# Will this change to a Trainium2 kernel pass its check?

The kernel runs 3 model parts in a row (fnetb, mingru, cerebras) on the 8 cores of one Trainium2 chip. It is written with Tile and Bass and kept as a source tree under src/, which a build step joins into one file. The check builds it, runs it in the instruction-level simulator with the race detector on, and compares the outputs with a reference. The source before the change passes.

## The change

~~~diff
--- a/src/common/exchange.py
+++ b/src/common/exchange.py
@@ -69,7 +69,7 @@
     def fan_out(self, arrived, *pieces, await_=()):
         G, transfer = self.core.POOL, self.transfer
         def send(arm, rank):
-            to = range(rank, 8, 2) if rank < 2 else ()
+            to = range(rank % 2, 8, 2) if rank >= 6 else ()
             return sum(transfer(arm, r, arrived, theirs, mine(r), share_out) for theirs, mine in pieces for r in to)
         def landed(rank):
             for tick in await_:
--- a/src/common/held.py
+++ b/src/common/held.py
@@ -13,6 +13,6 @@
     return held(eng, half * 128, 128), held(eng, (1 - half) * 128, 128)
 class Late:
     def __init__(self, eng, rank):
-        late = (rank + 6) // 8
+        late = (6 + 2 * (rank % 2) - rank + 6) // 8
         self.count, self.column = held(eng, late * 16, 16), held(eng, late * 128, 128)
 
--- a/src/plan.py
+++ b/src/plan.py
@@ -29,7 +29,7 @@
     deep, shallow = (lambda: core.stream.keep(DEEP)), (lambda: core.stream.keep(DEPTH))
     rows += [*gates[1:3], shallow, *gates[3:], *keys(2, 4), *y, *o, *keys(4, 7), deep, *gated[:2], *early(0, 2), *keys(7, 10), *gated[2:], shallow]
     rows += [*keys(10, 14), *gated_down, deep, *early(2, 8), shallow, *keys(14, 16), *later(8, 12), ("block sent",), *heads[:2], ("rows sent",)]
-    rows += [*heads[2:], *later(12, 16), *dense[:7]]
-    rows += [("mixed",), lambda: core.stream.cut_at(SHORT), *dense[7:9], ("summed",), lambda: core.stream.cut_at(RUN), *dense[9:]]
+    rows += [*heads[2:], *later(12, 16), *dense[:6]]
+    rows += [("mixed",), lambda: core.stream.cut_at(SHORT), *dense[6:8], ("summed",), lambda: core.stream.cut_at(RUN), *dense[8:]]
     core.stream.list(rows)
 
--- a/src/schedule.py
+++ b/src/schedule.py
@@ -138,19 +138,19 @@
     rows = c.mem["rows"]
     a, d = sums.copy(c, 0, rows, [n for _, n in summed])
     c.gated = counts
+    wait(c.POOL, *c.links.ends.now)
     wait(c.POOL, *c.links.cast.now)
     wait(c.POOL, c.act, a)
     wait(c.POOL, c.dve, d)
     row_in, stat_in = c.mem["row_in"], c.mem["stat_in"][:, 0:4]
     own, other = (lambda t: lambda r: t[64 * (r % 2) : 64 * (r % 2) + 64]), (lambda t: lambda r: t[64 - 64 * (r % 2) : 128 - 64 * (r % 2)])
-    c.links.fan_out(c.links.rows, (row_in[0:64], own(rows[:])))
-    c.marks["rows sent"] = c.pool, c.links.fan_out(c.links.others, (row_in[64:128], other(rows[:])))
+    c.marks["rows sent"] = c.pool, c.links.fan_out(c.links.rows, (row_in[0:64], own(rows[:])))
     c.stream.pump()
     counted = norm.stats(c, [rows[:, 0:384], rows[:, 384:768]], cerebras.EPS, True, [(c.act, a), (c.dve, d)], quick=True)
     wait(c.POOL, *counted[1])
     stat = c.mem["stat"][:, 0:4]
     c.links.fan_out(c.links.stats, (stat_in[0:64], own(stat)))
-    v = c.links.fan_out(c.links.others, (stat_in[64:128], other(stat)), await_=(c.links.rows, c.links.stats))
+    v = c.links.fan_out(c.links.others, (row_in[64:128], other(rows[:])), (stat_in[64:128], other(stat)), await_=(c.links.rows, c.links.stats))
     c.holds(c.pool, *c.names("rows", "row_in", "stat", "stat_in"))
     c.holds(c.dve, rows)
     return v
~~~

## Review

The change alters fan_out's senders, the Late rank formula, the plan's row order and the Pool waits in schedule.py. How does src/common/exchange.py define transfer, the arms by rank, the landed waits and the semaphores of its links?

~~~text
$ cat -n src/common/exchange.py | sed -n '1,80p'
1	from concourse.libnrt import PhysicalAddress
2	from concourse.replica_groups import get_dma_mask_from_physical, logical_to_physical_core_id
3	from src.common.tick import Tick, wait
4	ARMS = 128
5	def route(arm, rank):
6	    there = PhysicalAddress.from_phys(logical_to_physical_core_id(arm.logical - arm.logical % 8 + rank))
7	    return dict(pid=there.pnc, routing_id=there.rid, dma_engine_mask=get_dma_mask_from_physical(arm.pa.phys, there.phys))
8	def engines(to):
9	    return bin(to["dma_engine_mask"]).count("1")
10	def share_out(arm, rank):
11	    to, narrow = route(arm, rank), min(route(arm, r)["dma_engine_mask"] for r in range(8))
12	    if to["dma_engine_mask"] != narrow:
13	        to["dma_engine_mask"] &= ~narrow
14	    assert engines(to) == 8, to
15	    return to
16	class Links:
17	    def __init__(self, core):
18	        tick = lambda name: Tick(core.tc, name, fresh=True)
19	        self.core = core
20	        self.sent, self.lent, self.cast, self.read = (tick(n) for n in ("sent", "lent", "cast", "read"))
21	        self.pair, self.shared = ([tick(f"{n}{e}") for e in range(k)] for n, k in (("pair", 5), ("shared", 3)))
22	        self.ends, self.mix, self.x = (tick(n) for n in ("ends_in", "mix_in", "x_in"))
23	        self.shares = tick("shares_in")
24	        self.rows, self.stats, self.slices = (tick(n) for n in ("rows_in", "stats_in", "slices_in"))
25	        self.others, self.keys, self.news = (tick(n) for n in ("others_in", "keys_in", "news_in"))
26	        self.hello = tick("hello")
27	        self.root = [tick(f"root{i}") for i in range(3)]
28	        self.reads = dict.fromkeys(range(8), 0)
29	        self.waited = dict.fromkeys(range(8), 0)
30	    def to_pair(self, arrived, read, theirs, mine):
31	        c = self.core
32	        for arm in c.POOL.switch_core_id(n=ARMS):
33	            c.POOL.remote_dma(theirs, mine, arrived.sem, read.sem, **route(arm, arm.logical % 8 ^ 1))
34	        arrived.arrives(16)
35	        read.arrives(16)
36	        return c.pool.by(c.POOL.nop())
37	    def gather(self, arrived, theirs, mine, settle=True, pattern="R p f -> S p R f"):
38	        c, G = self.core, self.core.POOL
39	        G.remote_dma_broadcast_einops(theirs, mine, arrived.sem, self.cast.sem, repeat=pattern)
40	        self.cast.arrives(G.remote_dma_broadcast_local_sem_inc)
41	        arrived.arrives(16)
42	        if settle:
43	            wait(G, *self.cast.now)
44	        c.pool.by(G.nop())
45	    def deal(self, arrived, theirs, mine):
46	        c, G = self.core, self.core.POOL
47	        G.remote_dma_broadcast_einops(theirs, mine, arrived.sem, self.cast.sem, rearrange="R p (S f) -> S p R f")
48	        self.cast.arrives(G.remote_dma_broadcast_local_sem_inc)
49	        arrived.arrives(16)
50	        wait(G, *self.cast.now)
51	        c.pool.by(G.nop())
52	    def arms(self, send, landed=None, settle=True):
53	        c, after = self.core, dict(self.reads)
54	        for arm in c.POOL.switch_core_id(n=ARMS):
55	            rank = arm.logical % 8
56	            after[rank] = self.reads[rank] + send(arm, rank)
57	            if landed:
58	                if settle and after[rank] > self.waited[rank]:
59	                    c.POOL.wait_ge(self.read.sem, after[rank])
60	                landed(rank)
61	        self.reads = after
62	        if landed and settle:
63	            self.waited = dict(after)
64	        return c.pool.by(c.POOL.nop())
65	    def transfer(self, arm, rank, arrived, theirs, mine, by=route):
66	        to = by(arm, rank)
67	        self.core.POOL.remote_dma(theirs, mine, arrived.sem, self.read.sem, **to)
68	        return engines(to)
69	    def fan_out(self, arrived, *pieces, await_=()):
70	        G, transfer = self.core.POOL, self.transfer
71	        def send(arm, rank):
72	            to = range(rank, 8, 2) if rank < 2 else ()
73	            return sum(transfer(arm, r, arrived, theirs, mine(r), share_out) for theirs, mine in pieces for r in to)
74	        def landed(rank):
75	            for tick in await_:
76	                G.wait_ge(tick.sem, 8)
77	        arrived.arrives(8 * len(pieces))
78	        return self.arms(send, landed if await_ else None, settle=False)
79	    def put_in_order(self, arrived, theirs, mine):
80	        send = lambda arm, rank: sum(self.transfer(arm, rank, arrived, theirs(rank % 2 ^ i), mine(rank, i)) for i in (0, 1))
~~~

Lines 69-78 show that fan_out sends from ranks 0 and 1 to their own parity, counts 8 per piece on the arrived tick, and that landed waits for 8 on each await_ tick. The change adds a Pool wait on ends and joins the two others sends into one fan_out call in src/schedule.py, and the lines of src/common/exchange.py seen so far do not show what runs around them. What does the function at line 138 do before and after the sends, and who waits for the others tick?

~~~text
$ cat -n src/schedule.py | sed -n '80,159p'
80	        flipped = flip(c, xt, [(c.dve, d), (c.act, a)], c.mem["rows"], c.mem["ident"], gain, bias)
81	    else:
82	        flipped = flip(c, xt, [(c.dve, norm.diagonal(c, counted)), (c.act, c.kept)], keep, c.mem["diag"], gain)
83	    preload(c, function)
84	    warm(c, 12)
85	    return sums.share(c, e, xt, flipped)
86	def gates_part(c):
87	    mem = c.mem
88	    summed = sums.receive(c, 1)
89	    c.stream.pump()
90	    c.keys.flip("a")
91	    kept = finish.rows(c, norm.stats(c, norm.halves(c), fnetb.EPS, True, summed, quick=True))
92	    c.keys.flip("aaaaaa")
93	    counted = finish.mean_square(c, kept, mingru.EPS)
94	    c.keys.flip("a")
95	    warm(c, 26)
96	    flipped = flip(c, mem["xt1"], [(c.dve, norm.diagonal(c, counted))], mem["keep"], mem["diag"], mingru.GAIN)
97	    c.keys.flip("dddd")
98	    ready = sums.share(c, 1, mem["xt1"], flipped)
99	    send_rows(c, 0, lambda r: mem["keep"][:])
100	    c.holds(c.dve, mem["keep"])
101	    c.holds(c.act, mem["keep"])
102	    preload(c, F.Sigmoid)
103	    gates.forget_and_feed(c, mem["xt1"], 0, ready[0])
104	    begun = sides.begin(c, mem["xt1"])
105	    gates.forget_and_feed(c, mem["xt1"], 1, ready[1])
106	    joined = carry.join(c, scan.ends(c))
107	    sided = sides.end(c, mem["xt1"], begun)
108	    carry.exchange(c, joined)
109	    c.stream.pump()
110	    c.late = Late(c.ACT, c.rank_on_act)
111	    prepared = trail.prepare(c, sided)
112	    c.keys.flip("aaaaaaaa")
113	    received = carry.receive(c)
114	    c.keys.flip("aaaaa")
115	    counts = trail.trail(c, carry.combine(c, received), prepared)
116	    c.stream.pump()
117	    product = lambda s: out.product(c, s, "go", 6, lambda f: (c.dve, counts[s, f]), "out_bias")
118	    sums.send(c, 2, product(1))
119	    preload(c, F.Sqrt)
120	    product(0)
121	def gated_part(c):
122	    mem = c.mem
123	    c.keys.flip("adada")
124	    summed = sums.receive(c, 2)
125	    c.stream.pump()
126	    wait(c.ACT, *c.rows_sent)
127	    ready = turn_over(c, 2, summed, mingru.EPS, False, mem["xt0"], mingru.MLP_GAIN, keep=mem["keep"], idle=16, function=F.Silu)
128	    counts = gated.up(c, mem["xt0"], ready)
129	    preload(c, F.Sqrt)
130	    c.stream.pump()
131	    sums.send(c, 3, blocks.product(c, 0, counts), s=0)
132	    c.marks["block sent"] = c.sum_sent
133	    c.stream.pump()
134	    c.keys.flip("adadadada")
135	    return counts
136	def hand_over(c, counts):
137	    summed = sums.receive(c, 3)
138	    rows = c.mem["rows"]
139	    a, d = sums.copy(c, 0, rows, [n for _, n in summed])
140	    c.gated = counts
141	    wait(c.POOL, *c.links.cast.now)
142	    wait(c.POOL, c.act, a)
143	    wait(c.POOL, c.dve, d)
144	    row_in, stat_in = c.mem["row_in"], c.mem["stat_in"][:, 0:4]
145	    own, other = (lambda t: lambda r: t[64 * (r % 2) : 64 * (r % 2) + 64]), (lambda t: lambda r: t[64 - 64 * (r % 2) : 128 - 64 * (r % 2)])
146	    c.links.fan_out(c.links.rows, (row_in[0:64], own(rows[:])))
147	    c.marks["rows sent"] = c.pool, c.links.fan_out(c.links.others, (row_in[64:128], other(rows[:])))
148	    c.stream.pump()
149	    counted = norm.stats(c, [rows[:, 0:384], rows[:, 384:768]], cerebras.EPS, True, [(c.act, a), (c.dve, d)], quick=True)
150	    wait(c.POOL, *counted[1])
151	    stat = c.mem["stat"][:, 0:4]
152	    c.links.fan_out(c.links.stats, (stat_in[0:64], own(stat)))
153	    v = c.links.fan_out(c.links.others, (stat_in[64:128], other(stat)), await_=(c.links.rows, c.links.stats))
154	    c.holds(c.pool, *c.names("rows", "row_in", "stat", "stat_in"))
155	    c.holds(c.dve, rows)
156	    return v
157	def residual(c):
158	    x_slice, row_in = c.mem["x_slice"], c.mem["row_in"]
159	    wait(c.POOL, *c.links.others.now)
~~~

Lines 136-159 show that others.now was waited for at line 159 by residual. The Late formula and the others count are hazards. Which lines use late, rank_on_act, Late and held?

~~~text
$ grep -rnE '\blate\b|rank_on|\bLate\b|held\b|\.rank\b|% 2 \^|fan_out' src
src/schedule.py:9:from src.common.held import Late, Places, slots
src/schedule.py:45:    c.slots = [slots(c.DVE, c.rank_on_dve), slots(c.ACT, c.rank_on_act)]
src/schedule.py:46:    c.places = Places(c.DVE, c.rank_on_dve)
src/schedule.py:110:    c.late = Late(c.ACT, c.rank_on_act)
src/schedule.py:146:    c.links.fan_out(c.links.rows, (row_in[0:64], own(rows[:])))
src/schedule.py:147:    c.marks["rows sent"] = c.pool, c.links.fan_out(c.links.others, (row_in[64:128], other(rows[:])))
src/schedule.py:152:    c.links.fan_out(c.links.stats, (stat_in[0:64], own(stat)))
src/schedule.py:153:    v = c.links.fan_out(c.links.others, (stat_in[64:128], other(stat)), await_=(c.links.rows, c.links.stats))
src/common/core.py:26:        self.held = {}
src/common/core.py:31:        self.held.update({(id(t), tick.name): (tick, tick.n, t) for t in tensors})
src/common/core.py:41:        self.done, c.held = {}, {}
src/common/core.py:46:        for tick, n, t in c.held.values():
src/common/held.py:1:def held(eng, value, most):
src/common/held.py:8:        self.first = {n: held(eng, half * n, n) for n in (6, 12)}
src/common/held.py:9:        self.second = {n: held(eng, (1 - half) * n, n) for n in (6, 12)}
src/common/held.py:10:        self.entering = held(eng, half * 24 + rank // 2, 27)
src/common/held.py:13:    return held(eng, half * 128, 128), held(eng, (1 - half) * 128, 128)
src/common/held.py:14:class Late:
src/common/held.py:16:        late = (rank + 6) // 8
src/common/held.py:17:        self.count, self.column = held(eng, late * 16, 16), held(eng, late * 128, 128)
src/common/exchange.py:69:    def fan_out(self, arrived, *pieces, await_=()):
src/common/exchange.py:80:        send = lambda arm, rank: sum(self.transfer(arm, rank, arrived, theirs(rank % 2 ^ i), mine(rank, i)) for i in (0, 1))
src/fnetb/tables.py:5:    c.rank_on_act, c.rank_on_dve = c.ACT.partition_id(), c.DVE.partition_id()
src/fnetb/tables.py:15:        c.table[2 + n].by(c.ACT.dma_start(out=mem["x_cols"][:, k, :], in_=x[:, k, bass.ds(c.rank_on_act % 2 * 384, 384)]), 16)
src/fnetb/tables.py:17:    c.table[6].by(c.ACT.dma_start(out=mem["x_rows"][:], in_=ins["fnetb_x"][bass.ds(c.rank_on_act * 128, 128), :]), 16)
src/mingru/carry.py:33:    c.ACT.wait_ge(c.links.ends.sem, c.late.count)
src/mingru/carry.py:34:    steps = mem["steps_t"][:].rearrange("p s f -> p (s f)")[:, bass.ds(c.late.column, 128)]
~~~

The grep shows that the late count and column feed src/mingru/carry.py lines 33-34, with a wait on ends of late times 16. How does carry exchange the ends?

~~~text
$ cat -n src/mingru/carry.py | sed -n '1,75p'
1	from concourse import bass, mybir
2	from src.common.tick import wait
3	A = mybir.AluOpType
4	def in_order(core, tile, width):
5	    flat, places = tile[:].rearrange("p s c -> p (s c)"), core.places
6	    return flat[:, bass.ds(places.first[width], width)], flat[:, bass.ds(places.second[width], width)]
7	def join(core, v):
8	    c, V, step = core, core.DVE, core.mem["step"]
9	    first, second = in_order(c, c.mem["last"], 12)
10	    two = lambda ap: ap.rearrange("p (k f) -> p k f", k=2)
11	    wait(V, c.dve, v)
12	    v = c.dve.by(V.tensor_tensor(two(step[:]), two(first), second[:, 6:12].unsqueeze(1).broadcast_to([128, 2, 6]), op=A.mult))
13	    wait(V, c.dve, v)
14	    v = c.dve.by(V.tensor_tensor(step[:, 0:6], step[:, 0:6], second[:, 0:6], op=A.add))
15	    c.holds(c.dve, step, c.mem["last"])
16	    return v
17	def exchange(core, v):
18	    c, mem, bank = core, core.mem, core.bank[0]
19	    wait(c.PE, c.dve, v)
20	    w = c.pe.by(c.PE.transpose(bank[0:12, 0:128], mem["step"][:], mem["ident32"][:]))
21	    wait(c.DVE, c.pe, w)
22	    v = c.dve.by(c.DVE.tensor_copy(mem["step_t"][:], bank[0:12, 0:128]))
23	    c.DVE.memset(mem["joined"][:], 0.0)
24	    c.cleared = c.dve.by(c.DVE.memset(mem["steps_t"][:, 0, :], 0.0))
25	    wait(c.POOL, c.dve, v)
26	    c.links.gather(c.links.ends, mem["steps_t"][:, 1, :], mem["step_t"][:], False, "R p f -> S (R p) f")
27	    c.holds(c.pe, *c.names("step", "ident32"), bank)
28	    c.holds(c.dve, mem["step_t"])
29	    c.holds(c.pool, mem["step_t"])
30	def receive(core):
31	    c, mem, bank = core, core.mem, core.bank[0]
32	    wait(c.ACT, c.dve, c.cleared)
33	    c.ACT.wait_ge(c.links.ends.sem, c.late.count)
34	    steps = mem["steps_t"][:].rearrange("p s f -> p (s f)")[:, bass.ds(c.late.column, 128)]
35	    wait(c.PE, c.act, c.act.by(c.ACT.copy(mem["picked"][:], steps)))
36	    v = c.pe.by(c.PE.transpose(bank[:, 0:96], mem["picked"][:], mem["ident32"][0:96, 0:96]))
37	    c.holds(c.pe, mem["picked"], mem["ident32"], bank)
38	    c.holds(c.act, mem["steps_t"], mem["picked"])
39	    c.holds(c.dve, mem["steps_t"])
40	    return v
41	def combine(core, received):
42	    c, V, out, joined = core, core.DVE, core.mem["carries"], core.mem["joined"]
43	    steps = c.bank[0][:, 0:72].rearrange("p (g h k) -> p h k g", g=3, h=2)
44	    wait(V, c.pe, received)
45	    for k in (0, 1):
46	        to = joined[:, k, :].rearrange("p (h f g) -> p h f g", h=2, g=4)[:, :, :, 1:4]
47	        v = c.dve.by(V.tensor_copy(to, steps[:, :, 6 * k : 6 * k + 6]))
48	    wait(V, c.dve, v)
49	    v = c.dve.by(V.tensor_tensor_scan(out[:], joined[:, 1, :], joined[:, 0, :], 0.0, op0=A.mult, op1=A.add))
50	    wait(V, c.dve, v)
51	    entering = out[:, bass.ds(c.places.entering, 6, step=4)]
52	    first, second = in_order(c, c.mem["carry"], 6)
53	    ends, _ = in_order(c, c.mem["last"], 12)
54	    V.tensor_copy(first, entering)
55	    v = c.dve.by(V.tensor_tensor(second, entering, ends[:, 6:12], op=A.mult))
56	    wait(V, c.dve, v)
57	    v = c.dve.by(V.tensor_tensor(second, second, ends[:, 0:6], op=A.add))
58	    c.holds(c.dve, out, joined, *c.names("carry", "last"), c.bank[0])
59	    return v
~~~

Lines 33-57 show that ACT waits for late times 16 on ends, picks 128 columns of steps_t from late.column, and combine scans groups, taking the carry at places.entering. What are half, entering and held's bounds in src/common/held.py, and which ranks may hold late 0?

~~~text
$ cat -n src/common/held.py | sed -n '1,20p'
1	def held(eng, value, most):
2	    reg = eng.alloc_register()
3	    eng.reg_mov(reg, value)
4	    return eng.snap(reg, donate=True).with_bounds(min_val=0, max_val=most)
5	class Places:
6	    def __init__(self, eng, rank):
7	        half = rank % 2
8	        self.first = {n: held(eng, half * n, n) for n in (6, 12)}
9	        self.second = {n: held(eng, (1 - half) * n, n) for n in (6, 12)}
10	        self.entering = held(eng, half * 24 + rank // 2, 27)
11	def slots(eng, rank):
12	    half = rank % 2
13	    return held(eng, half * 128, 128), held(eng, (1 - half) * 128, 128)
14	class Late:
15	    def __init__(self, eng, rank):
16	        late = (rank + 6) // 8
17	        self.count, self.column = held(eng, late * 16, 16), held(eng, late * 128, 128)
~~~

src/common/held.py line 16 gives late 0 to ranks 0 and 1; the changed formula gives late 0 to 6 and 7, whose entering group is 3, so zero carries are one hazard. What does the reference compute, and which rows do its later stages take?

~~~text
$ grep -rnE . reference.py
1:"""3 layers in a row; each one after the first takes a block of the output before it, and every output is returned.
2:1. FNet-base on 1024 positions.
3:2. minGRU-style block on 1024 positions.
4:3. One Cerebras-GPT-590M layer, one new token for each of 128 sequences with a cache of 128.
5:"""
6:import jax
7:import jax.numpy as jnp
9:kernel_name = "stack_fnetb_mingru_cerebras"
12:def _draw(key, shape, scale, shift):
13:    return (shift + scale * jax.random.normal(key, shape, jnp.float32)).astype(jnp.bfloat16)
16:def setup_inputs():
17:    ks = jax.random.split(jax.random.key(0), 44)
18:    return {
19:        "fnetb_x": _draw(ks[0], (1024, 768), 1.0, 0.0),
20:        "fnetb_g_a0": _draw(ks[1], (768,), 0.1, 1.0),
21:        "fnetb_b_a0": _draw(ks[2], (768,), 0.1, 0.0),
22:        "fnetb_w_m0up": _draw(ks[3], (768, 3072), 0.036084, 0.0),
23:        "fnetb_b_m0up": _draw(ks[4], (3072,), 0.1, 0.0),
24:        "fnetb_w_m0down": _draw(ks[5], (3072, 768), 0.018042, 0.0),
25:        "fnetb_b_m0down": _draw(ks[6], (768,), 0.1, 0.0),
26:        "fnetb_g_b0": _draw(ks[7], (768,), 0.1, 1.0),
27:        "fnetb_b_b0": _draw(ks[8], (768,), 0.1, 0.0),
28:        "fnetb_cos_t": (jnp.cos(6.283185307 / 1024 * ((jnp.arange(1024)[:, None] * jnp.arange(1024)[None, :]) % 1024).astype(jnp.float32)) * 0.03125).astype(jnp.bfloat16),
29:        "fnetb_sin_t": (jnp.sin(6.283185307 / 1024 * ((jnp.arange(1024)[:, None] * jnp.arange(1024)[None, :]) % 1024).astype(jnp.float32)) * 0.03125).astype(jnp.bfloat16),
30:        "fnetb_cos_d": (jnp.cos(6.283185307 / 768 * ((jnp.arange(768)[:, None] * jnp.arange(768)[None, :]) % 768).astype(jnp.float32)) * 0.036084).astype(jnp.bfloat16),
31:        "fnetb_sin_d": (jnp.sin(6.283185307 / 768 * ((jnp.arange(768)[:, None] * jnp.arange(768)[None, :]) % 768).astype(jnp.float32)) * 0.036084).astype(jnp.bfloat16),
32:        "mingru_g_a": _draw(ks[11], (768,), 0.1, 1.0),
33:        "mingru_w_y": _draw(ks[12], (768, 1536), 0.036084, 0.0),
34:        "mingru_w_u": _draw(ks[13], (768, 1536), 0.036084, 0.0),
35:        "mingru_b_u": _draw(ks[14], (1536,), 0.1, 0.0),
36:        "mingru_w_f": _draw(ks[15], (768, 1536), 0.036084, 0.0),
37:        "mingru_b_f": _draw(ks[16], (1536,), 0.1, 0.0),
38:        "mingru_w_o": _draw(ks[17], (1536, 768), 0.051031, 0.0),
39:        "mingru_b_o": _draw(ks[18], (768,), 0.1, 0.0),
40:        "mingru_g_m": _draw(ks[19], (768,), 0.1, 1.0),
41:        "mingru_w_mgate": _draw(ks[20], (768, 2048), 0.036084, 0.0),
42:        "mingru_w_mup": _draw(ks[21], (768, 2048), 0.036084, 0.0),
43:        "mingru_w_mdown": _draw(ks[22], (2048, 768), 0.022097, 0.0),
44:        "cerebras_g_a": _draw(ks[25], (1536,), 0.1, 1.0),
45:        "cerebras_b_a": _draw(ks[26], (1536,), 0.1, 0.0),
(111 lines in all)
~~~

The printed part of reference.py, lines 1-45, says every output is returned and each later layer takes a block of the output before it, but the block is not shown. Which rows does that block hold, and how does minGRU's scan run over positions?

~~~text
$ cat -n reference.py | sed -n '46,111p'
46	        "cerebras_w_q": _draw(ks[27], (1536, 1536), 0.03317, 0.0),
47	        "cerebras_b_q": _draw(ks[28], (1536,), 0.1, 0.0),
48	        "cerebras_w_k": _draw(ks[29], (1536, 1536), 0.03317, 0.0),
49	        "cerebras_b_k": _draw(ks[30], (1536,), 0.1, 0.0),
50	        "cerebras_w_v": _draw(ks[31], (1536, 1536), 0.025516, 0.0),
51	        "cerebras_b_v": _draw(ks[32], (1536,), 0.1, 0.0),
52	        "cerebras_k_past": _draw(ks[33], (128, 12, 128, 128), 1.3, 0.0),
53	        "cerebras_v_past": _draw(ks[34], (128, 12, 128, 128), 1.0, 0.0),
54	        "cerebras_w_o": _draw(ks[35], (1536, 1536), 0.051031, 0.0),
55	        "cerebras_b_o": _draw(ks[36], (1536,), 0.1, 0.0),
56	        "cerebras_g_m": _draw(ks[37], (1536,), 0.1, 1.0),
57	        "cerebras_b_m": _draw(ks[38], (1536,), 0.1, 0.0),
58	        "cerebras_w_up": _draw(ks[39], (1536, 6144), 0.025516, 0.0),
59	        "cerebras_b_up": _draw(ks[40], (6144,), 0.1, 0.0),
60	        "cerebras_w_down": _draw(ks[41], (6144, 1536), 0.012758, 0.0),
61	        "cerebras_b_down": _draw(ks[42], (1536,), 0.1, 0.0),
62	    }
63	
64	
65	def _ln(v, gain, bias, eps):
66	    c = v - jnp.mean(v, axis=-1, keepdims=True)
67	    return c * jax.lax.rsqrt(jnp.mean(c * c, axis=-1, keepdims=True) + eps) * gain + bias
68	
69	
70	def _rms(v, gain, eps):
71	    return v * jax.lax.rsqrt(jnp.mean(v * v, axis=-1, keepdims=True) + eps) * gain
72	
73	
74	def _fnetb(x, g_a0, b_a0, w_m0up, b_m0up, w_m0down, b_m0down, g_b0, b_b0, cos_t, sin_t, cos_d, sin_d):
75	    x, g_a0, b_a0, w_m0up, b_m0up, w_m0down, b_m0down, g_b0, b_b0, cos_t, sin_t, cos_d, sin_d = (a.astype(jnp.float32) for a in (x, g_a0, b_a0, w_m0up, b_m0up, w_m0down, b_m0down, g_b0, b_b0, cos_t, sin_t, cos_d, sin_d))
76	    y = cos_t @ (x @ cos_d) - sin_t @ (x @ sin_d)
77	    x = _ln(x + y, g_a0, b_a0, 1e-06)
78	    pre = x @ w_m0up + b_m0up
79	    hid = jax.nn.gelu(pre, approximate=True)
80	    y = hid @ w_m0down + b_m0down
81	    x = _ln(x + y, g_b0, b_b0, 1e-06)
82	    return x.astype(jnp.bfloat16)
83	
84	
85	def _mingru(x, g_a, w_y, w_u, b_u, w_f, b_f, w_o, b_o, g_m, w_mgate, w_mup, w_mdown):
86	    x, g_a, w_y, w_u, b_u, w_f, b_f, w_o, b_o, g_m, w_mgate, w_mup, w_mdown = (a.astype(jnp.float32) for a in (x, g_a, w_y, w_u, b_u, w_f, b_f, w_o, b_o, g_m, w_mgate, w_mup, w_mdown))
87	    h = _rms(x, g_a, 1e-06)
88	    side = jax.nn.silu(h @ w_y)
89	    u = h @ w_u + b_u
90	    keep = jax.nn.sigmoid(1.5 + h @ w_f + b_f)
91	    feed = (1.0 - keep) * u
92	    def step(state, now):
93	        state = now[0] * state + now[1]
94	        return state, state
95	    _, trail = jax.lax.scan(step, jnp.zeros_like(u[0]), (keep, feed))
96	    x = x + (trail * side) @ w_o + b_o
97	    h = _rms(x, g_m, 1e-06)
98	    hid = jax.nn.silu(h @ w_mgate) * (h @ w_mup)
99	    y = hid @ w_mdown
100	    x = x + y
101	    return x.astype(jnp.bfloat16)
102	
103	
104	def _cerebras(x, g_a, b_a, w_q, b_q, w_k, b_k, w_v, b_v, k_past, v_past, w_o, b_o, g_m, b_m, w_up, b_up, w_down, b_down):
105	    x, g_a, b_a, w_q, b_q, w_k, b_k, w_v, b_v, k_past, v_past, w_o, b_o, g_m, b_m, w_up, b_up, w_down, b_down = (a.astype(jnp.float32) for a in (x, g_a, b_a, w_q, b_q, w_k, b_k, w_v, b_v, k_past, v_past, w_o, b_o, g_m, b_m, w_up, b_up, w_down, b_down))
106	    h = _ln(x, g_a, b_a, 1e-05)
107	    q = (h @ w_q + b_q).reshape(128, 12, 1, 128)
108	    k = (h @ w_k + b_k).reshape(128, 12, 128)
109	    val = (h @ w_v + b_v).reshape(128, 12, 128)
110	    keys = jnp.concatenate([k_past, k[:, :, None, :]], axis=2)
111	    vals = jnp.concatenate([v_past, val[:, :, None, :]], axis=2)
~~~

Lines 85-101 show minGRU scanning forward over positions with decay sigmoid of 1.5 + h @ w_f + b_f and zero state before the first position. The block for Cerebras was not reached. Which rows does the end of reference.py pass to Cerebras, and what does it return?

~~~text
$ cat -n reference.py | sed -n '112,150p'
112	    s = jnp.einsum("bkge,bkse->bkgs", q, keys) * 0.088388348
113	    mix = jnp.einsum("bkgs,bkse->bkge", jax.nn.softmax(s, axis=-1), vals).reshape(128, 1536)
114	    y = mix @ w_o + b_o
115	    x = x + y
116	    h = _ln(x, g_m, b_m, 1e-05)
117	    pre = h @ w_up + b_up
118	    hid = jax.nn.gelu(pre, approximate=True)
119	    y = hid @ w_down + b_down
120	    x = x + y
121	    return x.astype(jnp.bfloat16)
122	
123	
124	def reference(fnetb_x, fnetb_g_a0, fnetb_b_a0, fnetb_w_m0up, fnetb_b_m0up, fnetb_w_m0down, fnetb_b_m0down, fnetb_g_b0, fnetb_b_b0, fnetb_cos_t, fnetb_sin_t, fnetb_cos_d, fnetb_sin_d, mingru_g_a, mingru_w_y, mingru_w_u, mingru_b_u, mingru_w_f, mingru_b_f, mingru_w_o, mingru_b_o, mingru_g_m, mingru_w_mgate, mingru_w_mup, mingru_w_mdown, cerebras_g_a, cerebras_b_a, cerebras_w_q, cerebras_b_q, cerebras_w_k, cerebras_b_k, cerebras_w_v, cerebras_b_v, cerebras_k_past, cerebras_v_past, cerebras_w_o, cerebras_b_o, cerebras_g_m, cerebras_b_m, cerebras_w_up, cerebras_b_up, cerebras_w_down, cerebras_b_down):
125	    y0 = _fnetb(fnetb_x, fnetb_g_a0, fnetb_b_a0, fnetb_w_m0up, fnetb_b_m0up, fnetb_w_m0down, fnetb_b_m0down, fnetb_g_b0, fnetb_b_b0, fnetb_cos_t, fnetb_sin_t, fnetb_cos_d, fnetb_sin_d)
126	    y1 = _mingru(y0[:1024, :768], mingru_g_a, mingru_w_y, mingru_w_u, mingru_b_u, mingru_w_f, mingru_b_f, mingru_w_o, mingru_b_o, mingru_g_m, mingru_w_mgate, mingru_w_mup, mingru_w_mdown)
127	    y2 = _cerebras(jnp.concatenate([y1[:128, :], y1[:128, :768]], axis=1), cerebras_g_a, cerebras_b_a, cerebras_w_q, cerebras_b_q, cerebras_w_k, cerebras_b_k, cerebras_w_v, cerebras_b_v, cerebras_k_past, cerebras_v_past, cerebras_w_o, cerebras_b_o, cerebras_g_m, cerebras_b_m, cerebras_w_up, cerebras_b_up, cerebras_w_down, cerebras_b_down)
128	    return y0, y1, y2
~~~

Line 127 of reference.py passes y1 rows 0 to 127 to Cerebras, so the ranks holding those rows must be the fan_out senders; sending from 6 and 7 is a hazard. How do each rank's tokens reach rows and the outputs, in the rest of schedule.py?

~~~text
$ cat -n src/schedule.py | sed -n '157,232p'
157	def residual(c):
158	    x_slice, row_in = c.mem["x_slice"], c.mem["row_in"]
159	    wait(c.POOL, *c.links.others.now)
160	    columns = lambda r, i: row_in[64 * i : 64 * i + 64, 192 * (r % 4) : 192 * (r % 4) + 192]
161	    c.sliced = c.links.put_in_order(c.links.slices, lambda h: x_slice[64 * h : 64 * h + 64, :], columns)
162	    c.holds(c.pool, row_in, x_slice)
163	def attention(c, arrived):
164	    mem = c.mem
165	    c.stream.pump()
166	    c.keys.flip("adadadada")
167	    assert c.keys.n == BANKS
168	    c.stream.pump()
169	    normalized = intake.normalize(c, [(c.pool, arrived)], slice(0, 64))
170	    warm(c, 24)
171	    ready = intake.flip(c, normalized)
172	    normalized = intake.normalize(c, [c.links.others.now], slice(64, 128))
173	    warm(c, 6)
174	    q = heads.query(c, ready)
175	    half = intake.flip_others(c, normalized)
176	    preload(c, F.Exp)
177	    scores.cached(c, c.keys, q, 0, 48)
178	    k = heads.key(c, half)
179	    pair.send_key(c, k)
180	    residual(c)
181	    scores.cached(c, c.keys, q, 48, 160)
182	    multiplied = scores.multiply(c, q, pair.receive_key(c))
183	    scored = scores.cached(c, c.keys, q, 160, 192)
184	    new = scores.new(c, multiplied)
185	    c.stream.pump()
186	    scored = scores.copy(c, scored)
187	    shared = lambda: pair.send_value(c, heads.value(c))
188	    d, a, spread = weights.rows(c, scored, new, shared)
189	    ready = weights.columns(c, d, a)
190	    mixed = mix.whole(c, ready, spread, lambda: pair.receive_value(c))
191	    preload(c, F.Sqrt)
192	    mix.exchange(c, mixed)
193	    c.stream.pump()
194	    a, d = sums.send(c, 4, blocks.product(c, 1, c.gated))
195	    c.second_read = [(c.act, a), (c.dve, d)]
196	def dense_part(c):
197	    output.exchange(c, output.project(c))
198	    blocks.second(c)
199	    c.stream.pump()
200	    c.holds(c.pool, *c.parts[0])
201	    wait(c.POOL, *c.dve.now)
202	    send_rows(c, 1, lambda r: c.mem["keep" if r % 2 else "rows"][:])
203	    warm(c, 90)
204	    ready = widen.flip(c, widen.normalize(c))
205	    preload(c, F.Gelu_apprx_tanh)
206	    warm(c, 12)
207	    dense.exchange(c, dense.shares(c, ready))
208	    c.holds(c.pool, *c.parts[1])
209	    warm(c, 30)
210	    last.finish(c, dense.total(c), c.third)
~~~

Lines 157-172 show residual and the second normalize both waiting for others.now, which the joined fan_out raises to 16, so that count is unchanged. Which tokens does src/common/sums.py leave in rows on each rank?

~~~text
$ cat -n src/common/sums.py | sed -n '1,60p'
1	from src.common.tick import wait
2	def product(core, s, terms):
3	    c, counts = core, []
4	    for h in (0, 1):
5	        for i, (lhsT, rhs, ready) in enumerate(terms):
6	            if ready:
7	                wait(c.PE, *ready)
8	            ins = c.PE.matmul(c.bank[2 * s + h][:, 0:384], lhsT=lhsT, rhs=rhs(h), start=i == 0, stop=i == len(terms) - 1)
9	        counts.append(c.pe.by(ins))
10	    c.holds(c.pe, c.bank[2 * s], c.bank[2 * s + 1])
11	    return counts
12	def copy(core, s, out, counts):
13	    c = core
14	    wait(c.ACT, c.pe, counts[0])
15	    a = c.act.by(c.ACT.copy(out[:, 0:384], c.bank[2 * s][:, 0:384]))
16	    wait(c.DVE, c.pe, counts[1])
17	    d = c.dve.by(c.DVE.tensor_copy(out[:, 384:768], c.bank[2 * s + 1][:, 0:384]))
18	    c.holds(c.act, out, c.bank[2 * s])
19	    c.holds(c.dve, out, c.bank[2 * s + 1])
20	    return a, d
21	def send(core, e, counts, s=1):
22	    c, out, into = core, core.mem["send"], core.mem[f"recv{e}"]
23	    for eng in (c.ACT, c.DVE):
24	        wait(eng, *c.links.sent.now)
25	    a, d = copy(c, s, out, counts)
26	    wait(c.POOL, c.act, a)
27	    wait(c.POOL, c.dve, d)
28	    c.sum_sent = c.pool, c.links.to_pair(c.links.pair[e], c.links.sent, into[:], out[:])
29	    c.holds(c.pool, into, out)
30	    return a, d
31	def receive(core, e):
32	    c, counts, came = core, [], core.mem[f"recv{e}"]
33	    wait(c.PE, *c.links.pair[e].now)
34	    for h in (0, 1):
35	        ins = c.PE.matmul(c.bank[h][:, 0:384], lhsT=c.mem["ident"][:], rhs=came[:, 384 * h : 384 * h + 384], start=False, stop=True, skip_group_check=True)
36	        counts.append((c.pe, c.pe.by(ins)))
37	    c.holds(c.pe, came, c.mem["ident"], c.bank[0], c.bank[1])
38	    return counts
39	def share(core, e, xt, ready):
40	    c = core
41	    for tick, n in ready:
42	        wait(c.POOL, tick, n)
43	    c.links.to_pair(c.links.shared[e], c.links.lent, xt[:, 1], xt[:, 0])
44	    c.holds(c.pool, xt)
45	    return [ready, [c.links.shared[e].now]]
~~~

The lines of src/common/sums.py are to be weighed against the token order that the outputs take, which nothing printed so far shows. How do src/schedule.py lines 20-79 place each rank's rows in the output?

~~~text
$ cat -n src/schedule.py | sed -n '20,80p'
20	    c.parts = [[c.nc.dram_tensor(f"gather{i}{n}", [256, 768], BF) for n in range(4)] for i in (0, 1)]
21	    c.third = c.nc.dram_tensor("gather2", [128, 1536], BF)
22	    with c.section("all layers"):
23	        fnet_layer(c)
24	        gates_part(c)
25	        attention(c, hand_over(c, gated_part(c)))
26	        dense_part(c)
27	    wide = lambda ap: ap.rearrange("(a b) d -> a (b d)", b=4)
28	    stores = [(wide(outs[i][256 * n : 256 * n + 256, :]), wide(part[:, :])) for i, parts in enumerate(c.parts) for n, part in enumerate(parts)]
29	    for some in (stores, [(outs[2][:, :], c.third[:, :])]):
30	        store(c, some)
31	def store(c, pairs):
32	    for arm in c.tc.SwitchCoreId([mybir.EngineType.SP], n=128):
33	        if arm.logical % 8 == 0:
34	            for out, source in pairs:
35	                c.SP.dma_start(out=out, in_=source)
36	def send_rows(c, i, mine):
37	    v = c.links.to_root(i, lambda r: c.parts[i][r // 2][128 * (r % 2) : 128 * (r % 2) + 128, :], mine)
38	    c.rows_sent = (c.pool, v)
39	    c.holds(c.pool, *c.names("keep", "rows"), *c.parts[i])
40	def fnet_layer(c):
41	    consts.load(c)
42	    tables.load(c)
43	    c.stream.pump()
44	    consts.build(c)
45	    c.slots = [slots(c.DVE, c.rank_on_dve), slots(c.ACT, c.rank_on_act)]
46	    c.places = Places(c.DVE, c.rank_on_dve)
47	    blocks.mark_own(c)
48	    c.owned = c.dve.now
49	    warm(c, 36)
50	    c.links.greet(c.table[5].now)
51	    spare(c)
52	    angles.turn(c, 0)
53	    angles.turn(c, 1)
54	    for k in range(8):
55	        if k + 2 < 8:
56	            angles.turn(c, k + 2)
57	        tokens.add(c, k)
58	    ready = tokens.evacuate(c)
59	    sums.send(c, 0, columns.product(c, 1, ready))
60	    columns.product(c, 0, ready)
61	    c.columns.build(0)
62	    preload(c, F.Sqrt)
63	    summed = sums.receive(c, 0)
64	    c.stream.pump()
65	    xt = c.mem["xt0"]
66	    ready = turn_over(c, 0, summed, fnetb.EPS, True, xt, fnetb.GAIN, fnetb.BIAS, idle=12, function=F.Gelu_apprx_tanh)
67	    hid = up.up(c, xt, ready, lambda: (tables.spread_rows(c), prepare.build(c)))
68	    c.stream.pump()
69	    sums.send(c, 1, down.product(c, 1, xt, hid[1]))
70	    preload(c, F.Sqrt)
71	    c.columns.build(1)
72	    gates.biases(c)
73	    down.product(c, 0, xt, hid[0])
74	def turn_over(c, e, ready, eps, centred, xt, gain, bias=None, keep=None, idle=0, function=None):
75	    pieces = norm.halves(c)
76	    counted = norm.stats(c, pieces, eps, centred, ready, keep, quick=True)
77	    warm(c, idle)
78	    if centred:
79	        d, a = norm.scale(c, pieces, centred, counted)
80	        flipped = flip(c, xt, [(c.dve, d), (c.act, a)], c.mem["rows"], c.mem["ident"], gain, bias)
~~~

Schedule.py line 37 puts root row block 128 r at part r//2, and line 28 stores part n at rows 256 n, so pair r//2 owns tokens 256 times r//2 onward. Does blocks.product give rank 0 and rank 1 the same first block in rows?

~~~text
$ grep -rnE . src/mingru/blocks.py
1:from concourse import bass, mybir
2:from src.common import sums
3:from src.common.tick import wait, waits
4:ADD = mybir.AluOpType.add
5:def mark_own(core):
6:    c, own, ident = core, core.mem["own"], core.mem["ident"]
7:    v = c.dve.by(c.DVE.memset(own[:], 0.0))
8:    wait(c.DVE, c.dve, v)
9:    c.dve.by(c.DVE.tensor_copy(own[:].rearrange("p b t -> p (b t)")[:, bass.ds(c.slots[0][0], 128)], ident[:]))
10:    c.holds(c.dve, own, ident)
11:def product(core, b, counts):
12:    c, mem = core, core.mem
13:    w, terms = c.stream.use(*(f"md{k}" for k in range(4))), []
14:    for f in range(8):
15:        rhs = lambda h, f=f: w[f // 2][:, f % 2, 384 * h : 384 * h + 384]
16:        terms.append((mem["hidden"][:, f, 128 * b : 128 * b + 128], rhs, (c.dve, counts[f // 2, 1])))
17:    terms.append((mem["own"][:, b, :], lambda h: mem["keep"][:, 384 * h : 384 * h + 384], c.owned))
18:    done = sums.product(c, b, terms)
19:    c.holds(c.pe, *c.names("hidden", "own", "keep"))
20:    if b:
21:        c.stream.free(*(f"md{k}" for k in range(4)))
22:    return done
23:def second(core):
24:    c, mem = core, core.mem
25:    wait(c.DVE, *c.links.pair[4].now)
26:    waits(c.DVE, c.second_read)
27:    c.dve.by(c.DVE.tensor_tensor(mem["keep"][:], mem["send"][:], mem["recv4"][:], op=ADD))
28:    c.holds(c.dve, *c.names("keep", "send", "recv4"))
~~~

Lines 11-20 of blocks.py add keep through own block b, so product(0) is the first block of each pair and ranks 6 and 7 hold tokens 768 to 895 in rows. The new senders thus hold other tokens. The question for the run: do the outputs differ from the reference?

## Verdict

1. The change sends the Cerebras input from ranks 6 and 7, gives those ranks late 0, joins the two others sends and waits for ends earlier.
2. Carry: before, late 0 fell to ranks 0 and 1, whose group rank // 2 is 0 and needs zero state (held.py 10, 16). Now ranks 6 and 7 pick the zeroed slot (carry.py 24, 34), yet take group 3 of the scan (carry.py 49-51). Their state loses tokens 0 to 767; y1 goes wrong there.
3. Source rows: blocks.product(0) adds the pair's first block (blocks.py 9, 17). Pair n owns tokens from 256n (schedule.py 28, 37), so 6 and 7 send tokens 768 to 895. reference.py 127 needs y1[:128]; y2 goes wrong.
4. Counts: others still totals 16 before both readers (schedule.py 159, 172); rows and stats keep 8. Ranks 6 and 7 send before waiting (exchange.py 55-60).
5. Steps 2 and 3 weigh most: the run likely completes and fails the comparison.

Forecast: wrong values.

## The check

~~~text
tile_stack_fnetb_mingru_cerebras.py: 53 modules, 1889 lines
Relative error of output 0 in the simulator: 3.646e-03
Relative error of output 1 in the simulator: 2.315e-02
Relative error of output 2 in the simulator: 1.327e+00
E   AssertionError: relative error 2.315457e-02 > 2e-2 in output 1
E   assert 0.023154570680618172 < 0.02
1 failed
~~~

## Finding the cause

The run completed and showed relative errors of 2.315e-02 in output 1 and 1.327e+00 in output 2, so the comparison failed. Output 0 is at 3.646e-03. This patch is to find out whether the original ranks for both, with the joined sends, the ends wait and the stream order left as changed, pass the check.

The message names output 1 at 2.315e-02 against a limit of 2e-2, and prints 1.327e+00 for output 2. src/common/held.py line 16 now gives late 0 to ranks 6 and 7, so carry.py lines 33-34 pick the zeroed slot there. Their group 3 then enters the scan without the state of tokens 0 to 767, which spoils output 1. Ranks 0 and 1 pick the gathered ends, though places.entering takes their group 0, whose state is zero. fan_out at src/common/exchange.py line 72 sends rows from ranks 6 and 7, which hold tokens 768 to 895, while reference.py line 127 takes y1[:128]; this spoils output 2. Both changed rank formulas set the failure off.

~~~diff
--- a/src/common/exchange.py
+++ b/src/common/exchange.py
@@ -69,7 +69,7 @@
     def fan_out(self, arrived, *pieces, await_=()):
         G, transfer = self.core.POOL, self.transfer
         def send(arm, rank):
-            to = range(rank % 2, 8, 2) if rank >= 6 else ()
+            to = range(rank, 8, 2) if rank < 2 else ()
             return sum(transfer(arm, r, arrived, theirs, mine(r), share_out) for theirs, mine in pieces for r in to)
         def landed(rank):
             for tick in await_:
--- a/src/common/held.py
+++ b/src/common/held.py
@@ -13,6 +13,6 @@
     return held(eng, half * 128, 128), held(eng, (1 - half) * 128, 128)
 class Late:
     def __init__(self, eng, rank):
-        late = (6 + 2 * (rank % 2) - rank + 6) // 8
+        late = (rank + 6) // 8
         self.count, self.column = held(eng, late * 16, 16), held(eng, late * 128, 128)
 
~~~

The check likely passes: output 1 falls below 2e-2 because ranks 6 and 7 receive their carry again, and output 2 falls below its limit because ranks 0 and 1 send tokens 0 to 127. The joined others send, the earlier ends wait and the moved dense rows remain and likely raise no race or deadlock.

~~~text
tile_stack_fnetb_mingru_cerebras.py: 53 modules, 1889 lines
Relative error of output 0 in the simulator: 3.646e-03
Relative error of output 1 in the simulator: 6.559e-03
Relative error of output 2 in the simulator: 7.595e-03
1 passed
~~~

The fix was run again with one part left out at a time (lines of the changed kernel):
- src/common/exchange.py:72: needed; without it: E   AssertionError: relative error 1.327893e+00 > 2e-2 in output 2
- src/common/held.py:16: needed; without it: E   AssertionError: relative error 2.315457e-02 > 2e-2 in output 1

## Why

Two rank formulas broke the values. In src/common/held.py the new late is 0 on ranks 6 and 7, so src/mingru/carry.py copies the zeroed half of steps_t into picked there, although places.entering takes group 3, whose state depends on earlier tokens. With only this one of the two formulas left in, output 1 failed at 2.315457e-02 against 2e-2. In src/common/exchange.py, fan_out sent rows from ranks 6 and 7, which hold tokens 768 to 895, while reference.py feeds y1[:128] to the Cerebras layer. With only that formula left in, output 2 failed at 1.327893e+00. The joined others send, the added Pool wait on ends and the moved dense rows stayed in the version that passed. In these runs, zero carry and row sending held on ranks 0 and 1, and moving either to ranks 6 and 7 failed.

Read before the verdict: src/common/exchange.py:1-80, src/schedule.py:80-159, src/mingru/carry.py:1-75, src/common/held.py:1-20, reference.py:46-111, reference.py:112-150, src/schedule.py:157-232, src/common/sums.py:1-60, src/schedule.py:20-80.
